# Will this change to a Trainium2 kernel pass its check?

The kernel runs 3 model parts in a row (internlm, longf, tinymoe) on the 8 cores of one Trainium2 chip. It is written with Tile and Bass and kept as a source tree under src/, which a build step joins into one file. The check builds it, runs it in the instruction-level simulator with the race detector on, and compares the outputs with a reference. The source before the change passes.

## The change

~~~diff
--- a/src/internlm/config.py
+++ b/src/internlm/config.py
@@ -13,7 +13,12 @@
 CHUNKS = 2
 ANGLE_PARTS = (range(1), range(1, TILES))
 READ = 768
-FAR = WIDTH - READ
-OWN = TILES * ROWS
-BANK = 512
+NEAR_COLUMNS = READ // 8
+FAR_COLUMNS = (WIDTH - READ) // 8
+BOTH = FAR_COLUMNS + NEAR_COLUMNS
+PACK = TILES * FAR_COLUMNS + NEAR_COLUMNS
+OWN = (TILES - 1) * ROWS
+BANK_OWNERS = 3
+def spot(i):
+    return slice(BOTH + (i - 1) * FAR_COLUMNS, BOTH + i * FAR_COLUMNS) if i else slice(0, BOTH)
 
--- a/src/internlm/loads.py
+++ b/src/internlm/loads.py
@@ -1,7 +1,7 @@
 import concourse.bass as bass
 from src.common.stream import Load
 from src.common.types import P
-from src.internlm.config import ANGLE_PARTS, CHUNKS, ROWS, STEPS, TILES, WEIGHTS
+from src.internlm.config import ANGLE_PARTS, CHUNKS, READ, ROWS, STEPS, TILES, WEIGHTS
 def projection_loads(k, plan, c, weights):
     size = STEPS // CHUNKS
     for w in weights:
@@ -26,7 +26,7 @@
     yield from x[3:]
 def output_loads(k, plan, core):
     yield Load(plan.w_o, plan.w_o[:], k.ins["internlm_w_o"][:, :].rearrange("(g p) n -> p g n", p=P))
-    for i in range(TILES):
-        mine = plan.x_rows[i * ROWS : (i + 1) * ROWS, :]
-        yield Load(plan.x_rows, mine, k.ins["internlm_x"][bass.ds(core * ROWS + i * P, ROWS), :])
+    for i in range(1, TILES):
+        mine = plan.x_rows[(i - 1) * ROWS : i * ROWS, :]
+        yield Load(plan.x_rows, mine, k.ins["internlm_x"][bass.ds(core * ROWS + i * P, ROWS), 0:READ])
 
--- a/src/internlm/output.py
+++ b/src/internlm/output.py
@@ -1,64 +1,64 @@
 from src.common import rows
 from src.common.evac import copy
 from src.common.first import on_first
+from src.common.norms import add_parts
 from src.common.pe import chain
-from src.common.types import CORES, ENGINE, F32, P
-from src.internlm.config import BANK, FAR, OWN, QUERIES, READ, ROWS, TILES, WIDTH
-NEAR = rows.columns(0, READ, READ // 2)
-def share(k, banks, plan, i, columns, out, engine):
+from src.common.types import ALU, CORES, ENGINE, F32, P
+from src.internlm.config import BANK_OWNERS, BOTH, FAR_COLUMNS, NEAR_COLUMNS, OWN, QUERIES, READ, ROWS, TILES, spot
+HALVES = rows.columns(0, READ, READ // 2)
+FAR, FIRST = slice(0, FAR_COLUMNS), slice(FAR_COLUMNS, BOTH)
+def share(k, banks, plan, i, columns):
     bank = banks.take("share", [P, columns.stop - columns.start], F32)
     chain(k.nc, bank[:], [(plan.mixed[i][:, g, :], plan.w_o[:, g, columns]) for g in range(QUERIES)])
-    copy(k.nc, engine, out, bank[:])
-def sums(k, banks, plan, tiles, columns, landings, out, engine):
-    count = len(tiles) * ROWS
-    bank = banks.take("sums", [count, columns.stop - columns.start], F32)
-    mine = k.consts.ident[:OWN, tiles[0] * ROWS : tiles[0] * ROWS + count]
-    shares = [(k.consts.owners(n, len(tiles)), landing) for n, landing in enumerate(landings)]
-    chain(k.nc, bank[:], [(mine, plan.x_rows[:, columns]), *shares])
-    copy(k.nc, engine, out, bank[:])
+    return bank[:]
 def near_part(k, link, plan, i):
     part = plan.near_part.take()
-    for columns, engine in zip(NEAR, ("act", "dve")):
-        share(k, k.parts, plan, i, columns, part[:, columns], engine)
+    for columns, engine in zip(HALVES, ("act", "dve")):
+        copy(k.nc, engine, part[:, columns], share(k, k.parts, plan, i, columns))
     rows.scatter(link, plan.near_parts[i][:], part[:])
 def near_sum(k, link, plan, i):
-    for columns, engine in zip(NEAR, ("act", "dve")):
-        sums(k, k.flips, plan, [i], columns, [plan.near_parts[i][:, columns]], plan.y_rows[i][:, columns], engine)
+    mine = k.consts.ident[:OWN, (i - 1) * ROWS : i * ROWS]
+    for columns, engine in zip(HALVES, ("act", "dve")):
+        bank = k.flips.take("sums", [ROWS, READ // 2], F32)
+        pairs = [(mine, plan.x_rows[:, columns]), (k.consts.owners(), plan.near_parts[i][:, columns])]
+        chain(k.nc, bank[:], pairs)
+        copy(k.nc, engine, plan.y_rows[i][:, columns], bank[:])
     rows.gather(link, plan.y_near[i][:], plan.y_rows[i][:])
-def first_far(i):
-    return READ if i else 0
-def far_part(k, link, plan, i):
-    first, part = first_far(i), plan.far_part.take()
-    for n, columns in enumerate(rows.columns(first, WIDTH, BANK)):
-        out = part[:, columns.start - first : columns.stop - first]
-        share(k, k.parts, plan, i, columns, out, ("act", "dve")[n % 2])
-    rows.scatter(link, plan.far_parts[i][:], part[:, : WIDTH - first])
-def far_sum(k, plan):
-    tiles = range(TILES)
-    for n, columns in enumerate(rows.columns(READ, WIDTH, BANK)):
-        landings = [plan.far_parts[i][:, columns.start - first_far(i) : columns.stop - first_far(i)] for i in tiles]
-        out = plan.y_far[:, columns.start - READ : columns.stop - READ]
-        sums(k, k.far, plan, tiles, columns, landings, out, ("act", "dve")[n % 2])
-    for columns, engine in zip(NEAR, ("act", "dve")):
-        sums(k, k.far, plan, [0], columns, [plan.far_parts[0][:, columns]], plan.y_first[:, columns], engine)
+def by_owners(columns, width, count):
+    for first in range(0, CORES, count):
+        owners = slice(first, min(first + count, CORES))
+        yield owners, slice(columns + owners.start * width, columns + owners.stop * width)
+def far_part(k, link, plan, i, engines=("act", "dve")):
+    part, n = plan.far_part.take(), 0
+    part = part[:] if i == 0 else part[:, :, FAR]
+    for width, first, count, mine in ((FAR_COLUMNS, READ, BANK_OWNERS, FAR), (NEAR_COLUMNS, 0, CORES // 2, FIRST))[: 2 if i == 0 else 1]:
+        for owners, columns in by_owners(first, width, count):
+            bank = share(k, k.parts, plan, i, columns)
+            copy(k.nc, engines[n % len(engines)], part[:, owners, mine], bank.rearrange("t (s c) -> t s c", c=width))
+            n += 1
+    link.scatter(plan.far_parts[i][:], part, "R t S c -> S t R c")
+def far_sum(k, plan, i):
+    out = plan.y_far[:, spot(i)]
+    add_parts(k.nc, out, plan.far_parts[i][:])
+    k.nc.vector.tensor_tensor(out, out, plan.x_far[:, spot(i)], ALU.add)
 def send_far(link, plan):
-    pairs = [(lambda rank: plan.far[rank, :, :], plan.y_far[:]), (lambda rank: plan.first[rank, :, :], plan.y_first[:])]
-    plan.landed = link.to_first([plan.far[:, :, :], plan.first[:, :, :]], pairs)
+    plan.landed = link.to_first([plan.far[:, :, :]], [(lambda rank: plan.far[rank, :, :], plan.y_far[:])])
 def store_near(k, plan, tiles):
     def store():
         for i in tiles:
             k.nc.sync.dma_start(out=k.outs[0][i * P : (i + 1) * P, 0:READ], in_=plan.y_near[i][:])
     on_first(k.tc, store)
 def store_far(k, link, plan):
-    out, queue = k.outs[0], k.nc.sync
-    def put(i, columns, own, others):
-        tile = out[i * P : (i + 1) * P, columns]
-        queue.dma_start(out=tile[0:ROWS, :], in_=own)
-        queue.dma_start(out=tile[ROWS:, :].rearrange("(r t) c -> r t c", t=ROWS), in_=others)
+    out, far = k.outs[0], plan.far[1:, :, :].rearrange("r p c -> p r c")
+    def others(rows, first, width):
+        return rows[:, first + width : first + CORES * width].rearrange("t (r c) -> t r c", c=width)
     def store():
+        queue = k.nc.sync
         for i in range(TILES):
-            mine = slice(i * ROWS, (i + 1) * ROWS)
-            put(i, slice(READ, WIDTH), plan.y_far[mine, :], plan.far[1:, mine, :])
-        put(0, slice(0, READ), plan.y_first[:], plan.first[1:, :, :])
+            tile = out[i * P : (i + 1) * P, :]
+            at = spot(i).start
+            for first, width, at in ((READ, FAR_COLUMNS, at), (0, NEAR_COLUMNS, at + FAR_COLUMNS))[: 1 if i else 2]:
+                queue.dma_start(out=tile[:, first : first + width], in_=plan.y_far[:, at : at + width])
+                queue.dma_start(out=others(tile, first, width), in_=far[:, :, at : at + width])
     link.collect([plan.landed], store, ENGINE.SP)
 
--- a/src/internlm/plan.py
+++ b/src/internlm/plan.py
@@ -1,33 +1,48 @@
 from src.common.arena import A, B, C, D, Ring
 from src.common.memory import GATHERED, WORK, WORK_END, X_OWN, Y_ALL
 from src.common.types import BF16, CORES, F32, P
-from src.internlm.config import ANGLE_PARTS, CHUNKS, FAR, HEAD, OWN, QUERIES, READ, ROWS, STEPS, TILES, TURNED, WEIGHTS, WIDTH
+from src.internlm.config import (
+    ANGLE_PARTS,
+    BOTH,
+    CHUNKS,
+    FAR_COLUMNS,
+    HEAD,
+    OWN,
+    PACK,
+    QUERIES,
+    READ,
+    ROWS,
+    STEPS,
+    TILES,
+    TURNED,
+    WEIGHTS,
+    WIDTH,
+)
 class Plan:
     def __init__(self, k):
         a = k.arena
         tiles = range(TILES)
-        self.x = [a.sbuf("x", [P, WIDTH], BF16, C + 4096 * i, "load-attn1") for i in tiles]
+        self.x = [a.sbuf("x", [P, WIDTH], BF16, C + 4096 * i, "load-attn2" if i == TILES - 1 else "load-attn1") for i in tiles]
         s, self.w = k.area(C + 20_480, C + 36_864), [[None] * len(WEIGHTS) for _ in range(CHUNKS)]
         for w in (1, 2, 0):
             for c in range(CHUNKS):
                 name, width = WEIGHTS[w]
-                self.w[c][w] = s.take(name, [P, STEPS // CHUNKS, width], BF16, "load-attn1" if w else "load-attn2")
+                self.w[c][w] = s.take(name, [P, STEPS // CHUNKS, width], BF16, "load-attn2")
         self.xT = Ring(a, "xT", [P, STEPS, P], BF16, A, 2, "attn1")
         s = k.area(GATHERED, D + 36_864)
         self.near_parts = {i: s.take("near_parts", [P, READ], BF16, "load-attn2") for i in tiles if i}
-        self.far_parts = [s.take("far_parts", [P, FAR if i else WIDTH], BF16, "load-crit2") for i in tiles]
+        self.far_parts = [s.take("far_parts", [P, CORES, FAR_COLUMNS if i else BOTH], BF16, "load-crit2") for i in tiles]
         self.w_o = s.take("w_o", [P, QUERIES, WIDTH], BF16, "load-crit2")
         s = k.area(Y_ALL, Y_ALL + 20_480)
         self.y_near = {i: s.take("y_near", [P, READ], BF16, "load-attn2") for i in tiles if i}
         self.y_rows = {i: s.take("y_rows", [ROWS, READ], BF16, "attn1-ffn2") for i in tiles if i}
-        self.x_rows = s.take("x_rows", [OWN, WIDTH], BF16, "load-crit2")
-        self.first_xT = a.sbuf("first_xT", [P, STEPS, P], BF16, s.at, "attn1-attn2")
-        self.y_far = s.take("y_far", [OWN, FAR], BF16, "crit2-moe")
-        self.y_first = s.take("y_first", [ROWS, READ], BF16, "crit2-moe")
-        self.far = k.nc.dram_tensor("far", [CORES, OWN, FAR], BF16)
-        self.first = k.nc.dram_tensor("first", [CORES, ROWS, READ], BF16)
+        self.x_rows = s.take("x_rows", [OWN, READ], BF16, "load-attn2")
+        self.x_far = s.take("x_far", [P, PACK], BF16, "load-moe")
+        self.y_far = s.take("y_far", [P, PACK], BF16, "crit2-moe")
+        self.far = k.nc.dram_tensor("far", [CORES, P, PACK], BF16)
+        self.first_xT = a.sbuf("first_xT", [P, STEPS, P], BF16, A + 8192, "attn1-attn2")
         self.near_part = Ring(a, "near_part", [P, READ], BF16, B + 33_792, 2, "attn1-attn2")
-        self.far_part = Ring(a, "far_part", [P, WIDTH], BF16, B + 25_600, 2, "proj1-attn2")
+        self.far_part = Ring(a, "far_part", [P, CORES, BOTH], BF16, B + 25_600, 2, "proj1-attn2")
         self.junk = Ring(a, "junk", [P, WIDTH], BF16, A + 24_576, 1, "load-attn1")
         self.xg = Ring(a, "xg", [P, WIDTH], BF16, A + 28_672, 2, "load-attn1")
         self.gain = a.sbuf("gain", [P, WIDTH], BF16, B + 25_600, "load-attn1")
--- a/src/internlm/tokens.py
+++ b/src/internlm/tokens.py
@@ -1,8 +1,9 @@
+import concourse.bass as bass
 from src.common.evac import copy
 from src.common.norms import inverse_root, mean_square
 from src.common.pe import flip
 from src.common.types import ALU, BF16, F32, P
-from src.internlm.config import EPS, STEPS, WIDTH
+from src.internlm.config import EPS, FAR_COLUMNS, NEAR_COLUMNS, READ, STEPS, WIDTH, spot
 HALF = STEPS // 2
 def spread_gain(k, plan):
     size = WIDTH // 4
@@ -13,10 +14,14 @@
 def scale_tokens(k, plan, i):
     plan.scaled[i] = plan.xg.take()
     k.nc.vector.tensor_tensor(plan.scaled[i][:], plan.x[i][:], plan.gain[:], ALU.mult)
-def statistics(k, plan, i):
+def statistics(k, plan, i, core):
     one = slice(i, i + 1)
     mean_square(k.nc, plan.mean_square[:, one], plan.x[i][:], WIDTH, plan.junk.take()[:])
     inverse_root(k.nc, plan.root[:, one], plan.mean_square[:, one], EPS, k.consts.half[:])
+    mine = plan.x_far[:, spot(i)]
+    k.nc.gpsimd.tensor_copy(mine[:, :FAR_COLUMNS], plan.x[i][:, bass.ds(core * FAR_COLUMNS + READ, FAR_COLUMNS)])
+    if i == 0:
+        k.nc.gpsimd.tensor_copy(mine[:, FAR_COLUMNS:], plan.x[i][:, bass.ds(core * NEAR_COLUMNS, NEAR_COLUMNS)])
 def flip_tokens(k, plan, i):
     xT = plan.flipped[i] = plan.xT.take() if i else plan.first_xT
     blocks = plan.scaled[i][:].rearrange("t (p s) -> t s p", s=STEPS)
--- a/src/longf/plan.py
+++ b/src/longf/plan.py
@@ -23,6 +23,7 @@
         self.small = s.ring("small2", [P, 4, HEADS], F32, 4, "attn2-crit2")
         self.qkv = s.take("qkv2", [P, TILES, QKV], BF16, "attn2-crit2")
         self.qkT = s.take("qk2T", [P, 2, TOKENS], BF16, "attn2-crit2")
+        self.near_mask = s.take("near_mask", [NEAR, NEAR_TILES * P], BF16, "attn2-crit2")
         s = k.area(WORK, WORK_END - 1760)
         self.mix = s.take("mix2", [P, TOKENS], BF16, "attn2-ffn2")
         self.mix_all = s.take("mix2_all", [P, CORES, OWN], BF16, "attn2-ffn2")
@@ -30,24 +31,24 @@
         self.scored, self.weighted, self.flipped = {}, {}, {}
     def _near(self, k):
         a = k.arena
-        s = k.area(LATE, LATE + 24_576)
+        s = k.area(LATE, LATE + 4096)
         self.xT = s.ring("x2T", [P, STEPS, P], BF16, 2, "attn2-crit2")
         self.near_mix = s.take("near_mix", [P, NEAR], BF16, "attn2-crit2")
-        self.near_mask = s.take("near_mask", [NEAR, NEAR_TILES * P], BF16, "attn2-crit2")
+        self.near_owners = s.take("near_owners", [NEAR, NEAR_OWN], BF16, "attn2-crit2")
         self.picks = [s.take("pick", [P, NEAR], BF16, "attn2-crit2") for _ in range(2)]
+        s = k.area(LATE + 4096, LATE + 8192)
         self.near_hidden = s.take("near_hidden", [P, HIDDEN_STEPS, NEAR], BF16, "crit2")
         self.near_midT = s.take("near_midT", [P, STEPS, NEAR], BF16, "crit2")
         self.near_part = s.take("near_part", [NEAR, WIDTH], BF16, "crit2")
-        self.near_rows = s.take("near_rows", [NEAR_OWN, WIDTH], BF16, "crit2")
-        self.near_owners = s.take("near_owners", [NEAR, NEAR_OWN], BF16, "attn2-crit2")
         s = k.area(D + 3520, D + 8192)
         self.near_mix_all = s.take("near_mix_all", [P, CORES, NEAR], BF16, "load-crit2")
         self.near_parts = s.take("near_parts", [NEAR, WIDTH], BF16, "load-crit2")
+        self.near_rows = s.take("near_rows", [NEAR_OWN, WIDTH], BF16, "crit2")
         self.near_out_rows = a.sbuf("near_out_rows", [NEAR, WIDTH], BF16, D, "load-crit2")
         s = k.area(D + 1536, D + 3520)
         self.norms = s.take("norms", [P, 2, HALF], BF16, "attn2-ffn2")
         self.params = s.take("params", [P, 2 * STEPS + 1, 8], F32, "attn2-ffn2")
-        s = k.area(WORK_END - 1760, WORK_END)
+        s = k.area(WORK_END - 1760, WORK_END - 128)
         self.scratch = s.ring("scratch2", [P, 24], F32, 2, "crit2-ffn2")
     def _own(self, k):
         s = k.area(X_OWN, Y_ALL)
--- a/src/schedule.py
+++ b/src/schedule.py
@@ -58,7 +58,7 @@
             qkv1.project(k, p, i, c, (0,), (i, c) == (0, 0), c == 1)
         return {
             "load_w_o": lambda: self.load(loads1.output_loads(k, p, self.core)),
-            "stats": lambda i: tokens1.statistics(k, p, i),
+            "stats": lambda i: tokens1.statistics(k, p, i, self.pool_core),
             "flip": lambda i: tokens1.flip_tokens(k, p, i),
             "spread_gain": lambda: tokens1.spread_gain(k, p),
             "scale": lambda i: tokens1.scale_tokens(k, p, i),
@@ -77,8 +77,8 @@
             "mix": lambda i: attention1.mix_values(k, p, i),
             "near_part": lambda i: output1.near_part(k, self.link, p, i),
             "near_sum": lambda i: output1.near_sum(k, self.link, p, i),
-            "far_part": lambda i: output1.far_part(k, self.link, p, i),
-            "far_sum": lambda: output1.far_sum(k, p),
+            "far_part": lambda i, *engines: output1.far_part(k, self.link, p, i, engines or ("act", "dve")),
+            "far_sum": lambda i: output1.far_sum(k, p, i),
             "send_far": lambda: output1.send_far(self.link, p),
             "store_near": lambda *tiles: output1.store_near(k, p, tiles),
             "store_far": lambda: output1.store_far(k, self.link, p),
@@ -87,7 +87,7 @@
         k, p = self.k, self.two
         def last_links():
             arrivals = (p.mix_all, p.midT_all, *p.parts, self.three.parts, self.three.y_all)
-            self.connect([*(t[:] for t in arrivals), self.one.far[:, :, :], self.one.first[:, :, :]], 8, "last")
+            self.connect([*(t[:] for t in arrivals), self.one.far[:, :, :]], 8, "last")
         group = attention2.near_group()
         tile = attention2.tile_group
         near_steps = (
--- a/src/score.py
+++ b/src/score.py
@@ -68,31 +68,32 @@
 load_lift = step("load_lift")
 load_lower = step("load_lower")
 INTERNLM = (
-    spread_gain(), wake(20), scale(0), flip(0), stats(0), load_w_o(), load_biases(), load_rows(), load_lift(1),
+    spread_gain(), wake(20), scale(0), flip(0), stats(0), load_w_o(), load_biases(), load_rows(), load_lift(1, 0),
     kv(0, 0), scale(1), flip(1), stats(1), kv(0, 1), turn_key(), scale(2), load_heads(),
-    kv(1, 0), kv(1, 1), flip_key(), flip(2), stats(2), q(1, 0), q(1, 1), scale(3), turn(1),
-    kv(2, 0), flip(3), stats(3), kv(2, 1), flip_heads(1), q(2, 0), weigh(1), q(2, 1), scale(4), turn(2), late_consts(),
-    kv(3, 0), flip_weights(1), kv(3, 1), flip_heads(2), mix(1), q(3, 0), weigh(2), q(3, 1), turn(3), near_part(1), stats(4),
-    flip(4), flip_weights(2), kv(4, 0), flip_heads(3), mix(2), weigh(3), kv(4, 1), near_part(2), q(4, 0), q(4, 1),
-    flip_weights(3), turn(4), mix(3), flip_heads(4), near_part(3),
+    kv(1, 0), kv(1, 1), flip_key(), flip(2), stats(2), q(1, 0), q(1, 1), scale(3), turn(1), kv(2, 0),
+    flip(3), stats(3), kv(2, 1), flip_heads(1), q(2, 0), begin_weights(1), q(2, 1), end_weights(1), turn(2),
+    kv(3, 0), late_consts(), kv(3, 1), flip_weights(1), q(3, 0), flip_heads(2), mix(1), q(3, 1), begin_weights(2), turn(3), near_part(1),
+    end_weights(2), flip_heads(3), begin_weights(3), flip_weights(2), q(0, 0), mix(2), end_weights(3), near_part(2), q(0, 1),
+    flip_weights(3), mix(3), near_part(3), scale(4), turn_query(),
 )
 CROSSING = (
-    near_sum(1), near_sum(2), near_sum(3), mark_sent(1), load_lift(0, 0, after=1), near_consts(), flip2(0), project2(0), flip2(1),
-    flip_heads2(0), project2(1), flip_heads2(1), begin_weights(4), flip2(2), project2(2), end_weights(4), flip_heads2(2),
+    near_sum(1), near_sum(2), stats(4), flip(4), near_sum(3), mark_sent(1), load_lift(1, 1, after=1), load_lift(0, 1), near_consts(),
+    flip2(0), project2(0), flip2(1), flip_heads2(0), project2(1), flip_heads2(1), flip2(2), project2(2), flip_heads2(2),
 )
 LONGF = (
-    near_attend(0), near(0), near_attend(1), flip_weights(4), near_attend(2), mix(4), near_attend(3), mark_sent(2),
-    load_lift(0, 1, after=2), load_lower(0),
-    near_part(4), q(0, 0), q(0, 1), turn_query(), flip_rows(), flip_query(), far_part(1),
-    near(1), near(2), far_part(2), near_sum(4), near(3), near(4), near(5), near(6),
-    weigh(0), far_part(3), flip_weights(0), mix(0), flip2(3), project2(3), load_small(),
-    near(7), mark_sent(3), load_lift(2, after=3), flip_heads2(3), far_part(4), far_part(0), weigh2(0), weigh2(1), load_own(), widen_gain(),
+    near_attend(0), near_attend(1), near(0), near_attend(2), near_attend(3), mark_sent(2), load_lower(0, after=2),
+    kv(4, 0), kv(4, 1), q(4, 0), flip_rows(), flip_query(),
+    near(1), q(4, 1), near(2), far_part(1, "act"), near(3), near(4), near(5), near(6),
+    turn(4), flip_heads(4), far_part(2),
+    near(7), mark_sent(3), load_lift(0, 0, after=3), load_small(),
+    begin_weights(4), far_part(3), end_weights(4), flip_weights(4), weigh(0), mix(4), near_part(4), flip_weights(0), mix(0), widen_gain(),
 )
 TINYMOE = (
-    flip3(), far_sum(), links(), flip_weights2(0), mix2(0), weigh2(2), flip_weights2(1), lift(0, 0), mix2(1), lift(0, 1),
-    flip_weights2(2),
-    weigh2(3), mix2(2), lift(0, 2), lift(0, 3), flip_weights2(3), mix2(3), own(0), load_lower(1), load_lift(3),
-    load_lower(2), lift(1, 0), scales(), send_far(), lift(1, 1), lift(1, 2), factors(), gate(0), lift(1, 3), gate(1),
+    flip3(), near_sum(4), lift(0, 0), far_part(4), lift(0, 1), far_part(0), load_lift(2), lift(0, 2), flip2(3), project2(3),
+    far_sum(1), far_sum(2), flip_heads2(3), lift(0, 3), weigh2(0), weigh2(1), flip_weights2(0), mix2(0), far_sum(3),
+    flip_weights2(1), mix2(1), lift(1, 0), weigh2(2), far_sum(4), lift(1, 1), flip_weights2(2), mix2(2), weigh2(3), far_sum(0), load_own(), links(),
+    lift(1, 2), flip_weights2(3), mix2(3), own(0), load_lower(1), load_lift(3),
+    load_lower(2), scales(), send_far(), lift(1, 3), factors(), gate(0), gate(1),
     spread_norm(0), spread_norm(1), lower(0), lift(2, 0), lift(2, 1), own(1), lift(2, 2), lift(2, 3), own(2), mark_sent(6),
     load_lift(4, after=6), load_lower(3), load_lower(4), gate(2), lower(1), expert(3), own_lift(0), own_lift(1), own_lift(2),
     own_lower(0), own_lower(1), own_lower(2), own(3), own_lower(3), own_lower(4), own_lower(5), own(4),
--- a/src/tinymoe/plan.py
+++ b/src/tinymoe/plan.py
@@ -4,7 +4,7 @@
 from src.tinymoe.config import COLUMNS, EXPERTS, HIDDEN, HIDDEN_STEPS, SOURCE_WIDTH, STEPS, TOKENS, WIDTH
 MATRIX = 12_288
 PLACES = (
-    (A, "proj1-moe", A + 2 * MATRIX, "attn2-moe"),
+    (A, "crit2-moe", A + 2 * MATRIX, "attn2-moe"),
     (B, "load-moe", B + 2 * MATRIX, "crit2-moe"),
     (C + MATRIX, "ffn2-moe", C, "moe"),
     (A, "moe2", A + 2 * MATRIX, "moe2"),
@@ -33,6 +33,7 @@
         self.yT = d.take("yT", [P, source, TOKENS], BF16, "moe-moe2")
         self.squares = d.take("squares", [P, source, TOKENS], BF16, "moe")
         self.hidden = k.area(D, D + 1536).ring("hidden3", [P, HIDDEN_STEPS, TOKENS], BF16, 2, "moe-moe2")
+        s = k.area(WORK_END - 128, WORK_END)
         self.gain_raw = s.take("gain3", [P, STEPS // 2, 2], BF16, "attn2-moe2")
         self.gain = s.take("gain3_wide", [P, STEPS // 2, 2], F32, "attn2-moe2")
         self.gates = s.take("gates", [TOKENS, EXPERTS], BF16, "attn2-moe2")
~~~

## Review

The diff moves expert matrix A in src/tinymoe/plan.py from proj1-moe to crit2-moe and puts first_xT at A + 8192 for attn1-attn2. Which offsets and lifetimes do the PLACES hold?

~~~text
$ cat -n src/tinymoe/plan.py | sed -n '1,60p'
1	from src.common.arena import A, B, C, D
2	from src.common.memory import GATHERED, WORK, WORK_END
3	from src.common.types import BF16, CORES, F32, P
4	from src.tinymoe.config import COLUMNS, EXPERTS, HIDDEN, HIDDEN_STEPS, SOURCE_WIDTH, STEPS, TOKENS, WIDTH
5	MATRIX = 12_288
6	PLACES = (
7	    (A, "proj1-moe", A + 2 * MATRIX, "attn2-moe"),
8	    (B, "load-moe", B + 2 * MATRIX, "crit2-moe"),
9	    (C + MATRIX, "ffn2-moe", C, "moe"),
10	    (A, "moe2", A + 2 * MATRIX, "moe2"),
11	    (B, "moe2", B + 2 * MATRIX, "moe2"),
12	)
13	class Plan:
14	    def __init__(self, k):
15	        a = k.arena
16	        self.gate, self.up, self.down = [], [], []
17	        for lift, lift_life, lower, lower_life in PLACES:
18	            self.gate.append(a.sbuf("gate", [P, STEPS, HIDDEN], BF16, lift, lift_life))
19	            self.up.append(a.sbuf("up", [P, STEPS, HIDDEN], BF16, lift + MATRIX, lift_life))
20	            self.down.append(a.sbuf("down", [P, HIDDEN_STEPS, WIDTH], BF16, lower, lower_life))
21	        s = k.area(WORK + 2048, WORK_END - 1760)
22	        self.gated = s.ring("gated", [P, HIDDEN_STEPS, TOKENS], F32, 2, "moe-moe2")
23	        self.lifted = s.ring("lifted", [P, HIDDEN_STEPS, TOKENS], F32, 2, "moe-moe2")
24	        self.hT = s.take("hT", [P, STEPS, TOKENS], BF16, "moe-moe2")
25	        self.root = s.take("root3", [P, TOKENS], F32, "moe-moe2")
26	        self.factor = s.take("factor", [P, EXPERTS, TOKENS], F32, "moe-moe2")
27	        source = SOURCE_WIDTH // P
28	        d = k.area(D + 3520, GATHERED)
29	        self.scale = d.take("scale3", [TOKENS, 1], F32, "moe")
30	        self.high = d.take("high", [TOKENS, 1], BF16, "moe")
31	        self.low = d.take("low", [TOKENS, 1], F32, "moe")
32	        self.scales = d.take("scales", [TOKENS, 2, TOKENS], BF16, "moe")
33	        self.yT = d.take("yT", [P, source, TOKENS], BF16, "moe-moe2")
34	        self.squares = d.take("squares", [P, source, TOKENS], BF16, "moe")
35	        self.hidden = k.area(D, D + 1536).ring("hidden3", [P, HIDDEN_STEPS, TOKENS], BF16, 2, "moe-moe2")
36	        self.gain_raw = s.take("gain3", [P, STEPS // 2, 2], BF16, "attn2-moe2")
37	        self.gain = s.take("gain3_wide", [P, STEPS // 2, 2], F32, "attn2-moe2")
38	        self.gates = s.take("gates", [TOKENS, EXPERTS], BF16, "attn2-moe2")
39	        s = k.area(GATHERED, GATHERED + 10_240)
40	        self.parts = s.take("parts3", [TOKENS, CORES, COLUMNS], BF16, "ffn2-out")
41	        self.y_all = s.take("y3_all", [TOKENS, CORES, COLUMNS], BF16, "ffn2-out")
42	        self.total = s.take("total3", [TOKENS, COLUMNS], BF16, "ffn2-out")
43	        self.part = a.sbuf("part3", [TOKENS, WIDTH], BF16, C, "moe2-out")
~~~

PLACES lines 6-12 show A holding gate and up of the first place over two matrices of 12288, and down of it at A + 24576 for attn2-moe. The longf plan hunks shrink LATE areas to 4096 and move near_mask, near_rows and near_owners. Which bytes and lifetimes do these tiles have, and do the areas still hold them?

~~~text
$ cat -n src/longf/plan.py | sed -n '1,75p'
1	from src.common.arena import D
2	from src.common.memory import BIASES, EARLY, GATHERED, LATE, WEIGHTS2, WORK, WORK_END, X_OWN, Y_ALL
3	from src.common.types import BF16, CORES, F32, P
4	from src.longf.config import HALF, HEADS, HIDDEN_STEPS, NEAR, NEAR_OWN, NEAR_TILES, OWN, QKV, ROWS, STEPS, TILES, TOKENS, WIDTH
5	class Plan:
6	    def __init__(self, k):
7	        a = k.arena
8	        s = k.area(WEIGHTS2, X_OWN)
9	        self.w_qkv = s.take("w2_qkv", [P, STEPS, QKV], BF16, "load-attn2")
10	        self.w_o = s.take("w2_o", [P, STEPS, WIDTH], BF16, "load-ffn2")
11	        self.w_up = s.take("w2_up", [P, STEPS, HIDDEN_STEPS * P], BF16, "load-ffn2")
12	        self.w_down = s.take("w2_down", [P, HIDDEN_STEPS, WIDTH], BF16, "load-ffn2")
13	        s = k.area(BIASES, WORK)
14	        self.rows = s.take("rows", [ROWS, WIDTH], BF16, "load-ffn2")
15	        self.b_up = s.take("b_up", [HIDDEN_STEPS, P], BF16, "load-ffn2")
16	        self._attention(k)
17	        self._near(k)
18	        self._own(k)
19	    def _attention(self, k):
20	        s = k.area(EARLY, LATE)
21	        self.weights = s.ring("weights2", [P, 3, P], BF16, 4, "attn2-crit2")
22	        self.weightsT = s.ring("weights2T", [P, 3, P], BF16, 4, "attn2-crit2")
23	        self.small = s.ring("small2", [P, 4, HEADS], F32, 4, "attn2-crit2")
24	        self.qkv = s.take("qkv2", [P, TILES, QKV], BF16, "attn2-crit2")
25	        self.qkT = s.take("qk2T", [P, 2, TOKENS], BF16, "attn2-crit2")
26	        s = k.area(WORK, WORK_END - 1760)
27	        self.mix = s.take("mix2", [P, TOKENS], BF16, "attn2-ffn2")
28	        self.mix_all = s.take("mix2_all", [P, CORES, OWN], BF16, "attn2-ffn2")
29	        self.near_wide = s.take("near_wide", [NEAR, WIDTH], BF16, "crit2")
30	        self.scored, self.weighted, self.flipped = {}, {}, {}
31	    def _near(self, k):
32	        a = k.arena
33	        s = k.area(LATE, LATE + 24_576)
34	        self.xT = s.ring("x2T", [P, STEPS, P], BF16, 2, "attn2-crit2")
35	        self.near_mix = s.take("near_mix", [P, NEAR], BF16, "attn2-crit2")
36	        self.near_mask = s.take("near_mask", [NEAR, NEAR_TILES * P], BF16, "attn2-crit2")
37	        self.picks = [s.take("pick", [P, NEAR], BF16, "attn2-crit2") for _ in range(2)]
38	        self.near_hidden = s.take("near_hidden", [P, HIDDEN_STEPS, NEAR], BF16, "crit2")
39	        self.near_midT = s.take("near_midT", [P, STEPS, NEAR], BF16, "crit2")
40	        self.near_part = s.take("near_part", [NEAR, WIDTH], BF16, "crit2")
41	        self.near_rows = s.take("near_rows", [NEAR_OWN, WIDTH], BF16, "crit2")
42	        self.near_owners = s.take("near_owners", [NEAR, NEAR_OWN], BF16, "attn2-crit2")
43	        s = k.area(D + 3520, D + 8192)
44	        self.near_mix_all = s.take("near_mix_all", [P, CORES, NEAR], BF16, "load-crit2")
45	        self.near_parts = s.take("near_parts", [NEAR, WIDTH], BF16, "load-crit2")
46	        self.near_out_rows = a.sbuf("near_out_rows", [NEAR, WIDTH], BF16, D, "load-crit2")
47	        s = k.area(D + 1536, D + 3520)
48	        self.norms = s.take("norms", [P, 2, HALF], BF16, "attn2-ffn2")
49	        self.params = s.take("params", [P, 2 * STEPS + 1, 8], F32, "attn2-ffn2")
50	        s = k.area(WORK_END - 1760, WORK_END)
51	        self.scratch = s.ring("scratch2", [P, 24], F32, 2, "crit2-ffn2")
52	    def _own(self, k):
53	        s = k.area(X_OWN, Y_ALL)
54	        self.total = s.take("total2", [P, STEPS, OWN], BF16, "ffn2")
55	        self.midT = s.take("mid2T", [P, STEPS, OWN], BF16, "ffn2")
56	        s = k.area(WEIGHTS2, WEIGHTS2 + 4608)
57	        self.hidden = s.take("hidden2", [P, HIDDEN_STEPS, TOKENS], BF16, "ffn2-out")
58	        self.wide = s.take("wide2", [P, HALF], BF16, "ffn2-out")
59	        self.y = s.take("y2", [P, HALF], BF16, "ffn2-out")
60	        s = k.area(WEIGHTS2 + 4608, WEIGHTS2 + 13_824)
61	        self.part = [s.take("part2", [P, CORES, STEPS // 2, OWN], BF16, "moe") for _ in range(2)]
62	        s = k.area(GATHERED + 12_288, GATHERED + 20_480)
63	        self.midT_all = s.take("mid2T_all", [P, CORES, STEPS, OWN], BF16, "ffn2")
64	        self.x_own = s.take("x2_own", [P, HALF], BF16, "ffn2")
65	        self.eighth = s.take("b_down_eighth", [P, STEPS], F32, "ffn2")
66	        s = k.area(D + 28_672, D + 36_864)
67	        self.parts = [s.take("parts2", [P, CORES, STEPS // 2 * OWN], BF16, "ffn2") for _ in range(2)]
~~~

Lines 20-51 take tiles from EARLY, LATE and WORK_END areas with lives such as attn2-crit2 and crit2; LATE and EARLY come from src/common/memory.py by line 2. What are their values?

~~~text
$ cat -n src/common/memory.py | sed -n '1,40p'
1	from src.common.arena import C, D, END
2	from src.common.program import CONSTANTS_END
3	WEIGHTS2 = CONSTANTS_END
4	X_OWN = WEIGHTS2 + 23_040
5	Y_ALL = X_OWN + 2560
6	BIASES = Y_ALL + 5 * 4096
7	WORK = BIASES + 1792
8	WORK_END = END
9	EARLY = C
10	LATE = C + 12_288
11	GATHERED = D + 8192
~~~

The plans place tiles with lives such as crit2-moe through k.arena; line 1 of src/tinymoe/plan.py imports A, B, C and D from src/common/arena.py. How does the arena check overlaps of bytes and lives?

~~~text
$ cat -n src/common/arena.py | sed -n '1,80p'
1	from math import prod
2	from src.common.types import BYTES
3	SLOT = 36_864
4	A, B, C, D = (n * SLOT for n in range(4))
5	SMALL = 4 * SLOT
6	END = 212_800
7	BANK = 2048
8	PHASES = ("load", "attn1", "proj1", "attn2", "crit2", "ffn2", "moe", "moe2", "out")
9	def size_of(shape, dtype):
10	    return -(-prod(shape[1:]) * BYTES[dtype] // 32) * 32
11	class Arena:
12	    def __init__(self, tc, stack):
13	        self.pool = stack.enter_context(tc.sbuf_pool(name="arena", bufs=1))
14	        self.banks = stack.enter_context(tc.psum_pool(name="banks", bufs=1))
15	        self.spots = []
16	        self.count = 0
17	    def fresh(self, name):
18	        self.count += 1
19	        return f"{name}_{self.count}"
20	    def claim(self, name, at, size, life):
21	        first, last = (PHASES.index(x) for x in (life.split("-") * 2)[:2])
22	        assert at % 32 == 0 and at + size <= END, (name, at, size)
23	        for other, lo, hi, since, until in self.spots:
24	            clash = at < hi and lo < at + size and first <= until and since <= last
25	            assert not clash, f"{name} and {other} share bytes"
26	        self.spots.append((name, at, at + size, first, last))
27	    def put(self, name, shape, dtype, at):
28	        label = self.fresh(name)
29	        return self.pool.tile(list(shape), dtype, name=label, tag=label, offset=at)
30	    def sbuf(self, name, shape, dtype, at, life):
31	        self.claim(name, at, size_of(shape, dtype), life)
32	        return self.put(name, shape, dtype, at)
33	    def psum(self, name, shape, dtype, bank):
34	        assert bank + -(-prod(shape[1:]) * BYTES[dtype] // BANK) <= 8, name
35	        label = self.fresh(name)
36	        return self.banks.tile(list(shape), dtype, name=label, tag=label, offset=bank * BANK)
37	class Area:
38	    def __init__(self, arena, start, end):
39	        self.arena, self.at, self.end = arena, start, end
40	    def _room(self, name, shape, dtype, count=1):
41	        at = self.at
42	        self.at += size_of(shape, dtype) * count
43	        assert self.at <= self.end, f"{name} ends at {self.at}, past {self.end}"
44	        return at
45	    def take(self, name, shape, dtype, life):
46	        return self.arena.sbuf(name, shape, dtype, self._room(name, shape, dtype), life)
47	    def ring(self, name, shape, dtype, count, life):
48	        return Ring(self.arena, name, shape, dtype, self._room(name, shape, dtype, count), count, life)
49	class Banks:
50	    def __init__(self, arena, banks, width=1):
51	        self.arena, self.places, self.turn = arena, banks[::width], 0
52	    def take(self, name, shape, dtype):
53	        bank = self.places[self.turn % len(self.places)]
54	        self.turn += 1
55	        return self.arena.psum(name, shape, dtype, bank)
56	class Ring:
57	    def __init__(self, arena, name, shape, dtype, at, count, life):
58	        self.arena, self.name, self.shape, self.dtype, self.at, self.count, self.turn = arena, name, list(shape), dtype, at, count, 0
59	        self.size = size_of(shape, dtype)
60	        arena.claim(name, at, self.size * count, life)
61	    def take(self):
62	        at = self.at + self.size * (self.turn % self.count)
63	        self.turn += 1
64	        return self.arena.put(self.name, self.shape, self.dtype, at)
~~~

memory.py lines 9-10 put EARLY at C and LATE at C + 12288, and arena.py lines 20-26 compare declared phases, not the order of steps; line 64 makes a ring tile at each take. The x2T ring (longf plan line 34) thus starts at the bytes of gate of place 2 (C + MATRIX). TINYMOE now lists load_lift(2) before flip2(3). Which tiles does flip2 take and write?

~~~text
$ cat -n src/longf/tokens.py | sed -n '1,40p'
1	from src.common.evac import copy
2	from src.common.pe import cut, flip
3	from src.common.types import BF16, P
4	from src.longf.config import FIRST_TILE, STEPS, TILES
5	def rows_of(before, j):
6	    return before.y_near[FIRST_TILE + j][:]
7	def flip_tokens(k, plan, before, j):
8	    plan.flipped[j] = plan.xT.take()
9	    bank = k.flips.take("flip", [P, STEPS, P], BF16)
10	    flip(k.nc, bank, cut(rows_of(before, j)), k.consts.ident)
11	    copy(k.nc, "act" if j == TILES - 1 else "dve", plan.flipped[j][:], bank[:])
~~~

The longf tokens file is where the flip tile is made, and the order of load_lift(2) against flip2(3) decides the hazard of shared bytes at LATE. Where do src files define load_lift and flip2?

~~~text
$ grep -rnE 'load_lift|"flip2|flip2\(|\"load_lower|lift_loads|\.gate\b|\.up\b|\"project2|pool_core|def load\b|def run|TILES =|STEPS =|tile_scope|add_parts|load_lift\(2' src
src/tinymoe/tokens.py:7:SOURCE_STEPS = SOURCE_WIDTH // P
src/tinymoe/experts.py:14:    lift_matrix(k, plan, (plan.gate, plan.up)[which][x], sums[which], (2 * half, 2 * half + 1))
src/tinymoe/config.py:6:STEPS = WIDTH // 128
src/tinymoe/config.py:7:HIDDEN_STEPS = HIDDEN // 128
src/tinymoe/output.py:2:from src.common.norms import add_parts
src/tinymoe/output.py:11:    add_parts(k.nc, plan.total[:], plan.parts[:])
src/tinymoe/plan.py:16:        self.gate, self.up, self.down = [], [], []
src/tinymoe/plan.py:18:            self.gate.append(a.sbuf("gate", [P, STEPS, HIDDEN], BF16, lift, lift_life))
src/tinymoe/plan.py:19:            self.up.append(a.sbuf("up", [P, STEPS, HIDDEN], BF16, lift + MATRIX, lift_life))
src/tinymoe/loads.py:12:def lift_loads(k, plan, x, which):
src/tinymoe/loads.py:13:    for name, tile in [(("gate", plan.gate[x]), ("up", plan.up[x]))[n] for n in which]:
src/tinymoe/pipeline.py:13:        matrices = (plan.gate[x], plan.up[x])
src/score.py:35:flip2 = step("flip2")
src/score.py:36:project2 = step("project2")
src/score.py:68:load_lift = step("load_lift")
src/score.py:69:load_lower = step("load_lower")
src/score.py:71:    spread_gain(), wake(20), scale(0), flip(0), stats(0), load_w_o(), load_biases(), load_rows(), load_lift(1),
src/score.py:80:    near_sum(1), near_sum(2), near_sum(3), mark_sent(1), load_lift(0, 0, after=1), near_consts(), flip2(0), project2(0), flip2(1),
src/score.py:81:    flip_heads2(0), project2(1), flip_heads2(1), begin_weights(4), flip2(2), project2(2), end_weights(4), flip_heads2(2),
src/score.py:85:    load_lift(0, 1, after=2), load_lower(0),
src/score.py:88:    weigh(0), far_part(3), flip_weights(0), mix(0), flip2(3), project2(3), load_small(),
src/score.py:89:    near(7), mark_sent(3), load_lift(2, after=3), flip_heads2(3), far_part(4), far_part(0), weigh2(0), weigh2(1), load_own(), widen_gain(),
src/score.py:94:    weigh2(3), mix2(2), lift(0, 2), lift(0, 3), flip_weights2(3), mix2(3), own(0), load_lower(1), load_lift(3),
src/score.py:97:    load_lift(4, after=6), load_lower(3), load_lower(4), gate(2), lower(1), expert(3), own_lift(0), own_lift(1), own_lift(2),
src/schedule.py:41:    def load(self, loads):
src/schedule.py:45:        self.core, self.pool_core = self.k.nc.sync.partition_id(), self.k.nc.gpsimd.partition_id()
src/schedule.py:129:            "flip2": lambda j: tokens2.flip_tokens(k, p, self.one, j),
src/schedule.py:130:            "project2": lambda j: qkv2.project(k, p, j),
src/schedule.py:133:            "load_heads": lambda: self.load(loads2.head_loads(k, p, self.pool_core)),
src/schedule.py:153:            hidden[x] = experts3.gate(k, p, x, sums[x])
src/schedule.py:173:            "load_lift": lambda x, *which: self.load(loads3.lift_loads(k, p, x, which or (0, 1))),
src/schedule.py:174:            "load_lower": lambda x: self.load(loads3.lower_loads(k, p, x)),
src/schedule.py:185:def run(tc, ins, outs, stack):
src/internlm/config.py:4:TILES = TOKENS // 128
src/internlm/config.py:9:STEPS = WIDTH // 128
src/internlm/attention.py:6:BANK_TILES = 4
src/common/stream.py:15:    def load(self, loads, mark=None):
src/common/norms.py:38:def add_parts(nc, out, parts):
src/longf/config.py:3:TILES = TOKENS // 128
src/longf/config.py:7:STEPS = WIDTH // 128
(45 lines in all)
~~~

flip2(3) takes a new x2T tile (line 8) and copies into it (line 11); the score has load_lift(2) ahead of it after the change, whereas the old LONGF line 88 precedes line 89. Schedule line 173 loads place 2 through self.load. What does self.load do with after, and are steps emitted in score order?

~~~text
$ cat -n src/schedule.py | sed -n '1,58p'
1	from contextlib import ExitStack
2	from src import score
3	from src.common.exchange import exchange
4	from src.common.pe import keep_warm
5	from src.common.program import Program
6	from src.common.types import ENGINE, F32, P
7	from src.internlm import attention as attention1
8	from src.internlm import loads as loads1
9	from src.internlm import output as output1
10	from src.internlm import qkv as qkv1
11	from src.internlm import tokens as tokens1
12	from src.internlm.plan import Plan as Plan1
13	from src.longf import attention as attention2
14	from src.longf import loads as loads2
15	from src.longf import near, own
16	from src.longf import params as params2
17	from src.longf import qkv as qkv2
18	from src.longf import tokens as tokens2
19	from src.longf.plan import Plan as Plan2
20	from src.tinymoe import experts as experts3
21	from src.tinymoe import loads as loads3
22	from src.tinymoe import output as output3
23	from src.tinymoe import tokens as tokens3
24	from src.tinymoe.pipeline import Pipeline
25	from src.tinymoe.plan import Plan as Plan3
26	LATER_SENDS = 8
27	class Schedule:
28	    def __init__(self, k):
29	        self.k = k
30	        self.one, self.two, self.three = Plan1(k), Plan2(k), Plan3(k)
31	        self.links = ExitStack()
32	        self.link = self.mark = None
33	        self.steps = self.internlm() | self.longf() | self.tinymoe()
34	    def connect(self, outs, sends, stream=None, spare=0):
35	        self.links.close()
36	        self.link = self.links.enter_context(exchange(self.k.tc, outs, sends, stream, spare))
37	    def play(self, steps):
38	        for step in steps:
39	            self.mark = step.after
40	            self.steps[step.name](*step.numbers)
41	    def load(self, loads):
42	        self.k.stream.load(loads, self.mark)
43	    def begin(self):
44	        self.load(loads1.first_loads(self.k, self.one))
45	        self.core, self.pool_core = self.k.nc.sync.partition_id(), self.k.nc.gpsimd.partition_id()
46	        one, two = self.one, self.two
47	        arrivals = (*one.near_parts.values(), *one.y_near.values(), *one.far_parts, two.near_mix_all, two.near_parts, two.near_out_rows)
48	        self.connect([t[:] for t in arrivals], len(arrivals), spare=LATER_SENDS)
49	    def internlm(self):
50	        k, p = self.k, self.one
51	        def kv(i, c):
52	            if c == 0:
53	                qkv1.open_bank(k, p, i)
54	            qkv1.project(k, p, i, c, (1, 2), c == 0, (i, c) == (0, 1))
55	        def q(i, c):
56	            if (i, c) == (0, 0):
57	                qkv1.open_bank(k, p, i)
58	            qkv1.project(k, p, i, c, (0,), (i, c) == (0, 0), c == 1)
~~~

arena.py lines 27-29 create each SBUF tile with its own tag and an explicit offset, so the x2T tile of flip2(3), in slot 1 of the ring, is made over gate of place 2 after the load was issued. How does the library treat a new pool tile whose offset overlaps an earlier tile: does it wait for a release, or does it forget the old one?

~~~text
$ grep -rnE 'offset.*overlap|overlap.*(tile|slot|offset)|explicit offset|manual offset|offset=' docs
(library or docs, not printed)
~~~

Play lines 37-40 emit steps in score order. The docs grep pointed to lines 48-65 of docs/trainium-docs/programming-models/02-tile.md, the page on tile offsets, where a first write gets waits on earlier tiles of the same bytes. What happens there when an older tile is read again after the newer one was written?

~~~text
$ cat -n docs/trainium-docs/programming-models/02-tile.md | sed -n '46,68p'
(library or docs, not printed)
~~~

Schedule lines 41-42 hand loads and the after mark to k.stream.load, which the src grep placed at src/common/stream.py line 15. Does that stream emit its DMAs at once in score order, or later, so that load_lift(2) could land behind the copies of flip2(3)?

~~~text
$ cat -n src/common/stream.py | sed -n '1,60p'
1	from dataclasses import dataclass
2	from itertools import cycle, groupby
3	from typing import Any
4	@dataclass(frozen=True)
5	class Load:
6	    tile: Any
7	    out: Any
8	    src: Any
9	    queue: str = "sync"
10	class Stream:
11	    def __init__(self, tc, marks, ring=12, soft=3):
12	        self.tc, self.nc, self.marks, self.count = tc, tc.nc, marks, 0
13	        self.hard = cycle([tc.alloc_semaphore(f"stream_{n}") for n in range(ring)])
14	        self.soft = cycle([tc.alloc_semaphore(f"soft_{n}") for n in range(soft)])
15	    def load(self, loads, mark=None):
16	        for _, group in groupby(loads, key=lambda load: id(load.tile)):
17	            group = [(next(self.soft if load.queue == "gpsimd" else self.hard), load) for load in group]
18	            self.count += 1
19	            with self.tc.tile_critical(name=f"load_{self.count}", done={(sem, 16): [load.tile] for sem, load in group}):
20	                if mark is not None:
21	                    self.marks.hold(getattr(self.nc, group[0][1].queue), mark)
22	                for sem, load in group:
23	                    getattr(self.nc, load.queue).dma_start(out=load.out, in_=load.src).then_inc(sem, 16)
~~~

The docs page says the first write of a tile placed with offset= waits for the last use of earlier-written tiles on those bytes; stream.py lines 19-23 emit the DMA at its step, with no later deferral. Does the kernel use manual_schedule, and which constants size the x2T ring and the near_mask, near_mix and gain areas?

~~~text
$ grep -rnE 'manual_schedule|^(NEAR|NEAR_OWN|NEAR_TILES|QKV|HEADS|HIDDEN|EXPERTS|WIDTH|TOKENS|QUERIES|OWN|FIRST_TILE)\b.*=|no_reorder|priority' src
src/tinymoe/config.py:1:TOKENS = 96
src/tinymoe/config.py:2:WIDTH = 1536
src/tinymoe/config.py:4:EXPERTS = 5
src/tinymoe/config.py:5:HIDDEN = 512
src/schedule.py:186:    with tc.manual_schedule():
src/internlm/config.py:2:TOKENS = 640
src/internlm/config.py:3:WIDTH = 2048
src/internlm/config.py:8:QUERIES = 2
src/internlm/config.py:11:QKV = (QUERIES + 2) * HEAD
src/internlm/config.py:17:OWN = TILES * ROWS
src/internlm/output.py:7:NEAR = rows.columns(0, READ, READ // 2)
src/longf/config.py:1:TOKENS = 512
src/longf/config.py:2:WIDTH = 768
src/longf/config.py:5:HEADS = 2
src/longf/config.py:8:QKV = 3 * HEADS * HEAD
src/longf/config.py:9:HIDDEN = 3072
src/longf/config.py:11:OWN = TOKENS // 8
src/longf/config.py:17:FIRST_TILE = 1
src/longf/config.py:18:NEAR = 96
src/longf/config.py:19:NEAR_TILES = 3
src/longf/config.py:20:NEAR_OWN = NEAR // 8
~~~

The grep of src for load_lift named src/tinymoe/experts.py line 14 as the code that picks gate or up of a place, and the offsets page makes the last use of gate of place 2 decisive. Do the lift(2, n) steps read gate[2] on the PE?

~~~text
$ cat -n src/tinymoe/experts.py | sed -n '1,30p'
1	from src.common.pe import chain
2	from src.common.types import ALU, F32, FN, P
3	from src.tinymoe.config import BANK_COLUMNS, EXPERTS, HIDDEN_STEPS, SOURCE_WIDTH, STEPS, TOKENS, WIDTH
4	def lift_banks(k, count=2):
5	    return [k.lifts.take("lift", [P, HIDDEN_STEPS, TOKENS], F32) for _ in range(count)]
6	def lift_matrix(k, plan, w, bank, steps):
7	    for f in steps:
8	        last = chain(k.nc, bank[:, f, :], [(w[:, s, f * P : (f + 1) * P], plan.hT[:, s, :]) for s in range(STEPS)])
9	    return last
10	def lift(k, plan, x, quarter, sums):
11	    which, half = divmod(quarter, 2)
12	    if half == 0:
13	        sums += lift_banks(k, 1)
14	    lift_matrix(k, plan, (plan.gate, plan.up)[which][x], sums[which], (2 * half, 2 * half + 1))
15	def gate(k, plan, x, sums):
16	    nc = k.nc
17	    gated, lifted, hidden = plan.gated.take(), plan.lifted.take(), plan.hidden.take()
18	    wide = [P, HIDDEN_STEPS, TOKENS]
19	    nc.vector.tensor_tensor(gated[:], sums[0][:], plan.root[:].unsqueeze(1).to_broadcast(wide), ALU.mult)
20	    nc.scalar.activation(gated[:], gated[:], FN.Silu)
21	    nc.vector.tensor_tensor(lifted[:], sums[1][:], plan.factor[:, x, :].unsqueeze(1).to_broadcast(wide), ALU.mult)
22	    nc.vector.tensor_tensor(hidden[:], gated[:], lifted[:], ALU.mult)
23	    return hidden
24	def lower(k, plan, x, hidden, sums):
25	    if x == EXPERTS - 1:
26	        for c, bank in enumerate(sums):
27	            residual(k, plan, c, bank)
28	    for c, bank in enumerate(sums):
29	        for f in range(HIDDEN_STEPS):
30	            columns = plan.down[x][:, f, c * BANK_COLUMNS : (c + 1) * BANK_COLUMNS]
~~~

Manual scheduling is on (schedule line 186), and lift reads gate[2] when lift(2, 0) runs (experts line 14). Longf WIDTH is 768, so x2T takes 6 * 128 * 2 = 1536 bytes per slot from LATE, which equals C + 12288, the start of gate[2]. What does the check report for the changed kernel?

## Verdict

1. The change moves load_lift(2) ahead of flip2(3) and project2(3) in TINYMOE. Before, LONGF had flip2(3) and project2(3) in line 88 and load_lift(2, after=3) in line 89.
2. Bytes: gate[2] is at C + 12288 (tinymoe plan lines 5 and 9). LATE is C + 12288 (memory line 10) and the x2T ring begins there with two slots of 1536 bytes. Slot 1, taken by the fourth flip, covers C + 13824 to C + 15360, inside the 12288 bytes of gate[2].
3. The arena compares declared phases: ffn2-moe against attn2-crit2 passes, whatever the step order.
4. Tile makes the first write of a tile placed with offset= wait for the last use of earlier-written tiles on those bytes (offsets page, lines 48-58). Before, gate[2] waited for project2(3). Now the load writes gate[2] first, so the copy of flip2(3) waits for the last lift(2, n) that reads gate[2]. Those matmuls come later in the score, and, under manual scheduling, likely behind the project2(3) matmuls on the same PE, which read x2T. This closes a cycle.
5. Closed by sizes: LATE holds 3072 + 192 + 32 + 384 = 3680 of 4096; D + 3520 holds 1536 * 3 = 4608 of 4672; the gain area holds 32 + 64 + 32 = 128.
6. Still open: send counts of the links, the semaphore marks, the room of EARLY and the x_far arithmetic. None outweighs step 4.

Forecast: deadlock.

## The check

~~~text
tile_stack_internlm_longf_tinymoe.py: 40 modules, 1549 lines
E   concourse.bass_interp.DeadlockException: Deadlock detected!
E   Tile x2_own_84_194 (needed by I-1862, InstDMACopy from src/longf/loads.py:31) is waiting for a slot of tag 'x2_own_84' (without tag= or offset=, a tile's tag is its name) of pool 'arena' (bufs=1); live tiles on the bytes of that tag's free slots: far_parts_27_137.
E   Tile x2T_308_1611 (needed by I-1619, InstTensorCopy from src/common/evac.py:4) is waiting for a slot of tag 'x2T_308' (without tag= or offset=, a tile's tag is its name) of pool 'arena' (bufs=1); live tiles on the bytes of that tag's free slots: gate_94_204.
E   Tile mid2T_all_83_193 (needed by I-1871, InstRemoteDMABroadcastHostgenTriggerAnt from src/common/exchange.py:24) is waiting for a slot of tag 'mid2T_all_83' (without tag= or offset=, a tile's tag is its name) of pool 'arena' (bufs=1); live tiles on the bytes of that tag's free slots: far_parts_26_136, far_parts_27_137.
E   If tiles on the same bytes must be live at the same time, give one of them other bytes, for example with offset= or a larger ring window.
Core 0 deadlocked waiting for tile slot x2_own_84_194 (space=SB, bytes=98304, tag=Some("x2_own_84_arena_97")) in I-1862
Core 0 deadlocked waiting for tile slot x2T_308_1611 (space=SB, bytes=196608, tag=Some("x2T_308_arena_97")) in I-1619
Core 0 deadlocked waiting for tile slot mid2T_all_83_193 (space=SB, bytes=786432, tag=Some("mid2T_all_83_arena_97")) in I-1871
(cores stuck: [0]; every core's waits and its program are in check.log)
1 failed
~~~

## Finding the cause

The check reported a deadlock: an x2T tile waits for bytes of a gate tile, and x2_own and mid2T_all wait for far_parts. The open point on room in EARLY did not stop the build. What do the exact lines of the TINYMOE list say, and do the load_own and far_sum steps stand behind flip2(3)?

~~~text
$ cat -n src/score.py | sed -n '70,106p'
70	INTERNLM = (
71	    spread_gain(), wake(20), scale(0), flip(0), stats(0), load_w_o(), load_biases(), load_rows(), load_lift(1, 0),
72	    kv(0, 0), scale(1), flip(1), stats(1), kv(0, 1), turn_key(), scale(2), load_heads(),
73	    kv(1, 0), kv(1, 1), flip_key(), flip(2), stats(2), q(1, 0), q(1, 1), scale(3), turn(1), kv(2, 0),
74	    flip(3), stats(3), kv(2, 1), flip_heads(1), q(2, 0), begin_weights(1), q(2, 1), end_weights(1), turn(2),
75	    kv(3, 0), late_consts(), kv(3, 1), flip_weights(1), q(3, 0), flip_heads(2), mix(1), q(3, 1), begin_weights(2), turn(3), near_part(1),
76	    end_weights(2), flip_heads(3), begin_weights(3), flip_weights(2), q(0, 0), mix(2), end_weights(3), near_part(2), q(0, 1),
77	    flip_weights(3), mix(3), near_part(3), scale(4), turn_query(),
78	)
79	CROSSING = (
80	    near_sum(1), near_sum(2), stats(4), flip(4), near_sum(3), mark_sent(1), load_lift(1, 1, after=1), load_lift(0, 1), near_consts(),
81	    flip2(0), project2(0), flip2(1), flip_heads2(0), project2(1), flip_heads2(1), flip2(2), project2(2), flip_heads2(2),
82	)
83	LONGF = (
84	    near_attend(0), near_attend(1), near(0), near_attend(2), near_attend(3), mark_sent(2), load_lower(0, after=2),
85	    kv(4, 0), kv(4, 1), q(4, 0), flip_rows(), flip_query(),
86	    near(1), q(4, 1), near(2), far_part(1, "act"), near(3), near(4), near(5), near(6),
87	    turn(4), flip_heads(4), far_part(2),
88	    near(7), mark_sent(3), load_lift(0, 0, after=3), load_small(),
89	    begin_weights(4), far_part(3), end_weights(4), flip_weights(4), weigh(0), mix(4), near_part(4), flip_weights(0), mix(0), widen_gain(),
90	)
91	TINYMOE = (
92	    flip3(), near_sum(4), lift(0, 0), far_part(4), lift(0, 1), far_part(0), load_lift(2), lift(0, 2), flip2(3), project2(3),
93	    far_sum(1), far_sum(2), flip_heads2(3), lift(0, 3), weigh2(0), weigh2(1), flip_weights2(0), mix2(0), far_sum(3),
94	    flip_weights2(1), mix2(1), lift(1, 0), weigh2(2), far_sum(4), lift(1, 1), flip_weights2(2), mix2(2), weigh2(3), far_sum(0), load_own(), links(),
95	    lift(1, 2), flip_weights2(3), mix2(3), own(0), load_lower(1), load_lift(3),
96	    load_lower(2), scales(), send_far(), lift(1, 3), factors(), gate(0), gate(1),
97	    spread_norm(0), spread_norm(1), lower(0), lift(2, 0), lift(2, 1), own(1), lift(2, 2), lift(2, 3), own(2), mark_sent(6),
98	    load_lift(4, after=6), load_lower(3), load_lower(4), gate(2), lower(1), expert(3), own_lift(0), own_lift(1), own_lift(2),
99	    own_lower(0), own_lower(1), own_lower(2), own(3), own_lower(3), own_lower(4), own_lower(5), own(4),
100	    store_near(1, 2, 3, 4), store_far(), expert(4), own(5), lower(4), finish(0), own(6), own(7), finish(1), finish(2),
101	)
~~~

The message names gate_94_204 and x2T_308_1611 as the pair on shared bytes, while far_parts_27 blocks x2_own. Which waits does check.log list for the instructions that read those tiles?

~~~text
$ grep -rnE 'gate_94|x2T_308|far_parts_2[67]_|I-1619|I-1862' check.log
2:Core 0, ins I-1622, InstMatmult from src/common/pe.py:6 deadlocked waiting for instruction I-1619, InstTensorCopy from src/common/evac.py:4 to complete in instruction I-1622
3:Core 0, ins I-1623, InstMatmult from src/common/pe.py:6 deadlocked waiting for instruction I-1619, InstTensorCopy from src/common/evac.py:4 to complete in instruction I-1623
5:Core 0, ins I-1624, InstMatmult from src/common/pe.py:6 deadlocked waiting for instruction I-1619, InstTensorCopy from src/common/evac.py:4 to complete in instruction I-1624
7:Core 0, ins I-1625, InstMatmult from src/common/pe.py:6 deadlocked waiting for instruction I-1619, InstTensorCopy from src/common/evac.py:4 to complete in instruction I-1625
9:Core 0, ins I-1626, InstMatmult from src/common/pe.py:6 deadlocked waiting for instruction I-1619, InstTensorCopy from src/common/evac.py:4 to complete in instruction I-1626
11:Core 0, ins I-1627, InstMatmult from src/common/pe.py:6 deadlocked waiting for instruction I-1619, InstTensorCopy from src/common/evac.py:4 to complete in instruction I-1627
14:Core 0, ins I-1628, InstTensorCopy from src/common/evac.py:4 deadlocked waiting for instruction I-1619, InstTensorCopy from src/common/evac.py:4 to start in instruction I-1628
446:Core 0, ins I-1863, InstDMACopy from src/longf/loads.py:31 deadlocked waiting for instruction I-1862, InstDMACopy from src/longf/loads.py:31 to start in instruction I-1863
952:Core 0, ins I-2210, InstMatmult from src/longf/own.py:11 deadlocked waiting for instruction I-1862, InstDMACopy from src/longf/loads.py:31 to complete in instruction I-2210
2675:Core 0, ins I-3584, BassTilePoolBoundary (release boundary of pool banks) from src/main.py:10 deadlocked waiting for instruction I-1619, InstTensorCopy from src/common/evac.py:4 to complete in instruction I-3584
3277:Core 0, ins I-3585, BassTilePoolBoundary (release boundary of pool arena) from src/main.py:10 deadlocked waiting for instruction I-1619, InstTensorCopy from src/common/evac.py:4 to complete in instruction I-3585
3398:Core 0, ins I-3585, BassTilePoolBoundary (release boundary of pool arena) from src/main.py:10 deadlocked waiting for instruction I-1862, InstDMACopy from src/longf/loads.py:31 to complete in instruction I-3585
4618:Core 0, ins I-3869, BassTileRelease from test_sim_stack_internlm_longf_tinymoe.py::865 deadlocked waiting for instruction I-1862, InstDMACopy from src/longf/loads.py:31 to complete in instruction I-3869
5558:Core 0, ins I-3920, BassTileRelease from test_sim_stack_internlm_longf_tinymoe.py::865 deadlocked waiting for instruction I-1862, InstDMACopy from src/longf/loads.py:31 to complete in instruction I-3920
6443:Core 0, ins I-4144, BassTileRelease from test_sim_stack_internlm_longf_tinymoe.py::865 deadlocked waiting for instruction I-1619, InstTensorCopy from src/common/evac.py:4 to complete in instruction I-4144
[cut]
~~~

A cure by moving load_lift(2), which has no after= on line 92, depends on the last reads of the tiles at LATE. Where do the tiles at LATE get their last reads?

~~~text
$ grep -rnE 'near_mix\b|near_owners|plan\.picks|near_hidden|near_midT|plan\.near_part\b|near_rows|plan\.flipped\[j\]|plan\.xT' src/longf
src/longf/tokens.py:8:    plan.flipped[j] = plan.xT.take()
src/longf/tokens.py:11:    copy(k.nc, "act" if j == TILES - 1 else "dve", plan.flipped[j][:], bank[:])
src/longf/near.py:13:    for n, pick in enumerate(plan.picks):
src/longf/near.py:19:    k.consts.spread_owners(plan.near_owners[:])
src/longf/near.py:28:    wide_chain(k, out, [bias, *((pick[:], rows_of(before, n)) for n, pick in enumerate(plan.picks))], True, False)
src/longf/near.py:45:            scale_and_shift(k.nc, engine, plan.near_midT[:, s, :], bank[:, n, :], gain, bias)
src/longf/near.py:47:    bank = k.sums.take("near_hidden", [P, HIDDEN_STEPS, NEAR], F32)
src/longf/near.py:51:        pairs = [(plan.w_up[:, s, f * P : (f + 1) * P], plan.near_midT[:, s, :]) for s in range(STEPS)]
src/longf/near.py:53:    k.nc.scalar.activation(plan.near_hidden[:], bank[:], FN.Gelu_apprx_tanh)
src/longf/near.py:59:        chain(k.nc, out[h][:, n * P : (n + 1) * P], [(plan.near_midT[:, s, :], k.consts.eighth[:])], start=False, stop=False)
src/longf/near.py:61:    pairs = [(plan.near_hidden[:, f, :], plan.w_down[:, f, :]) for f in range(HIDDEN_STEPS)]
src/longf/near.py:64:        copy(k.nc, engine, plan.near_part[:, HALVES[h]], plan.near_down[h][:])
src/longf/near.py:65:    rows.scatter(link, plan.near_parts[:], plan.near_part[:])
src/longf/near.py:68:    wide_chain(k, out, [(plan.near_owners[:], plan.near_parts[:])], True, True)
src/longf/near.py:69:    norm_rows(k, plan, plan.near_rows[:], out)
src/longf/near.py:70:    rows.gather(link, plan.near_out_rows[:], plan.near_rows[:])
src/longf/plan.py:36:        self.near_mix = s.take("near_mix", [P, NEAR], BF16, "attn2-crit2")
src/longf/plan.py:37:        self.near_owners = s.take("near_owners", [NEAR, NEAR_OWN], BF16, "attn2-crit2")
src/longf/plan.py:40:        self.near_hidden = s.take("near_hidden", [P, HIDDEN_STEPS, NEAR], BF16, "crit2")
src/longf/plan.py:41:        self.near_midT = s.take("near_midT", [P, STEPS, NEAR], BF16, "crit2")
src/longf/plan.py:46:        self.near_rows = s.take("near_rows", [NEAR_OWN, WIDTH], BF16, "crit2")
src/longf/attention.py:61:    link.gather(plan.near_mix_all[:], plan.near_mix[:], "R e t -> S e R t")
src/longf/qkv.py:9:    chain(k.nc, out[:], [bias, *((plan.flipped[j][:, s, :], plan.w_qkv[:, s, :]) for s in range(STEPS))])
~~~

The list shows load_lift(2) on line 92 ahead of flip2(3) and project2(3); far_sum(3), far_sum(4) and load_own stand behind them. check.log names I-1619, the ACT copy, which matmuls await; longf qkv line 9 reads the flipped tile. Does the check pass with the load moved behind project2(3)?

The check names x2T_308 waiting for bytes of the live tile gate_94, with matmuls from src/common/pe.py line 6 waiting for the copy I-1619. The change put load_lift(2) on line 92 of src/score.py ahead of flip2(3) and project2(3). The load writes gate[2] at C + 12288, where LATE and the x2T ring begin. The copy of flip2(3) then waits for the last read of gate[2], in the lift(2, n) steps of line 97. Those stand behind project2(3), whose matmuls (src/longf/qkv.py line 9) need that copy, so the waits close a cycle. The waits of x2_own and mid2T_all on far_parts are likely consequences: far_sum(3) and far_sum(4) stand later, on lines 93 and 94.

~~~diff
--- a/src/score.py
+++ b/src/score.py
@@ -89,7 +89,7 @@
     begin_weights(4), far_part(3), end_weights(4), flip_weights(4), weigh(0), mix(4), near_part(4), flip_weights(0), mix(0), widen_gain(),
 )
 TINYMOE = (
-    flip3(), near_sum(4), lift(0, 0), far_part(4), lift(0, 1), far_part(0), load_lift(2), lift(0, 2), flip2(3), project2(3),
+    flip3(), near_sum(4), lift(0, 0), far_part(4), lift(0, 1), far_part(0), lift(0, 2), flip2(3), project2(3), load_lift(2),
     far_sum(1), far_sum(2), flip_heads2(3), lift(0, 3), weigh2(0), weigh2(1), flip_weights2(0), mix2(0), far_sum(3),
     flip_weights2(1), mix2(1), lift(1, 0), weigh2(2), far_sum(4), lift(1, 1), flip_weights2(2), mix2(2), weigh2(3), far_sum(0), load_own(), links(),
     lift(1, 2), flip_weights2(3), mix2(3), own(0), load_lower(1), load_lift(3),
~~~

The build likely schedules without a cycle, since the load of gate[2] now waits for the reads of x2T by project2(3), which stand earlier. The outputs likely agree with the reference and the check passes, with send counts and marks as the remaining risk.

~~~text
tile_stack_internlm_longf_tinymoe.py: 40 modules, 1549 lines
E   concourse.bass_interp.DeadlockException: Deadlock detected!
E   Tile x2_own_84_194 (needed by I-1862, InstDMACopy from src/longf/loads.py:31) is waiting for a slot of tag 'x2_own_84' (without tag= or offset=, a tile's tag is its name) of pool 'arena' (bufs=1); live tiles on the bytes of that tag's free slots: far_parts_27_137.
E   Tile score2_333_1770 (needed by I-1771, InstMatmult from src/longf/attention.py:26) is waiting for a slot of tag 'score2_333' (without tag= or offset=, a tile's tag is its name) of pool 'banks' (bufs=1); live tiles on the bytes of that tag's free slots: lift_332_1745.
E   Tile mid2T_all_83_193 (needed by I-1871, InstRemoteDMABroadcastHostgenTriggerAnt from src/common/exchange.py:24) is waiting for a slot of tag 'mid2T_all_83' (without tag= or offset=, a tile's tag is its name) of pool 'arena' (bufs=1); live tiles on the bytes of that tag's free slots: far_parts_27_137.
E   If tiles on the same bytes must be live at the same time, give one of them other bytes, for example with offset= or a larger ring window.
Core 0 deadlocked waiting for tile slot x2_own_84_194 (space=SB, bytes=98304, tag=Some("x2_own_84_arena_97")) in I-1862
Core 0 deadlocked waiting for tile slot score2_333_1770 (space=PSUM, bytes=262144, tag=Some("score2_333_banks_100")) in I-1771
Core 0 deadlocked waiting for tile slot mid2T_all_83_193 (space=SB, bytes=786432, tag=Some("mid2T_all_83_arena_97")) in I-1871
(cores stuck: [0]; every core's waits and its program are in check.log)
1 failed
~~~

The first cycle's x2T wait is gone from the output, and a PSUM wait remains: score2 of src/longf/attention.py line 26 waits for the bank of a lift tile. Which banks do k.lifts, k.parts, k.flips and the pool of score2 cover in src?

~~~text
$ grep -rnE 'Banks\(|banks\(|k\.(scores|lifts|mixes|weights|flips|parts|sums|far|lowers|accumulate|queries|pairs|tail)\b.*take|\.take\("|self\.(lifts|scores|flips|parts|sums|far) ?=' src
src/tinymoe/tokens.py:10:        bank, mine = k.flips.take("flip", [P, SOURCE_STEPS // 2, TOKENS], BF16), range(b, SOURCE_STEPS, 2)
src/tinymoe/tokens.py:21:    total = k.sums.take("squares", [TOKENS, 1], F32)
src/tinymoe/tokens.py:32:    root = k.sums.take("root", [P, TOKENS], F32)
src/tinymoe/tokens.py:35:    factor = k.sums.take("factor", [P, EXPERTS, TOKENS], F32)
src/tinymoe/experts.py:4:def lift_banks(k, count=2):
src/tinymoe/experts.py:5:    return [k.lifts.take("lift", [P, HIDDEN_STEPS, TOKENS], F32) for _ in range(count)]
src/tinymoe/experts.py:13:        sums += lift_banks(k, 1)
src/tinymoe/experts.py:40:def output_banks(k):
src/tinymoe/plan.py:24:        self.hT = s.take("hT", [P, STEPS, TOKENS], BF16, "moe-moe2")
src/tinymoe/plan.py:25:        self.root = s.take("root3", [P, TOKENS], F32, "moe-moe2")
src/tinymoe/plan.py:26:        self.factor = s.take("factor", [P, EXPERTS, TOKENS], F32, "moe-moe2")
src/tinymoe/plan.py:29:        self.scale = d.take("scale3", [TOKENS, 1], F32, "moe")
src/tinymoe/plan.py:30:        self.high = d.take("high", [TOKENS, 1], BF16, "moe")
src/tinymoe/plan.py:31:        self.low = d.take("low", [TOKENS, 1], F32, "moe")
src/tinymoe/plan.py:32:        self.scales = d.take("scales", [TOKENS, 2, TOKENS], BF16, "moe")
src/tinymoe/plan.py:33:        self.yT = d.take("yT", [P, source, TOKENS], BF16, "moe-moe2")
src/tinymoe/plan.py:34:        self.squares = d.take("squares", [P, source, TOKENS], BF16, "moe")
src/tinymoe/plan.py:37:        self.gain_raw = s.take("gain3", [P, STEPS // 2, 2], BF16, "attn2-moe2")
src/tinymoe/plan.py:38:        self.gain = s.take("gain3_wide", [P, STEPS // 2, 2], F32, "attn2-moe2")
src/tinymoe/plan.py:39:        self.gates = s.take("gates", [TOKENS, EXPERTS], BF16, "attn2-moe2")
src/tinymoe/plan.py:41:        self.parts = s.take("parts3", [TOKENS, CORES, COLUMNS], BF16, "ffn2-out")
src/tinymoe/plan.py:42:        self.y_all = s.take("y3_all", [TOKENS, CORES, COLUMNS], BF16, "ffn2-out")
src/tinymoe/plan.py:43:        self.total = s.take("total3", [TOKENS, COLUMNS], BF16, "ffn2-out")
src/tinymoe/pipeline.py:12:        banks, gated, lifted, hidden = lift_banks(k), plan.gated.take(), plan.lifted.take(), plan.hidden.take()
src/schedule.py:124:            "wake": lambda n: keep_warm(k.nc, k.flips.take("warm", [P, P], F32)[:], k.consts.ident[:], n),
src/schedule.py:159:                self.sums = experts3.output_banks(k)
src/internlm/tokens.py:11:        columns, bank = slice(n * size, (n + 1) * size), k.spread.take("gain", [P, size], F32)
src/internlm/tokens.py:29:        bank = k.flips.take("flip", [P, HALF, P], BF16)
src/internlm/output.py:11:    bank = banks.take("share", [P, columns.stop - columns.start], F32)
src/internlm/output.py:22:        bank = k.flips.take("sums", [ROWS, READ // 2], F32)
src/internlm/plan.py:33:        self.near_parts = {i: s.take("near_parts", [P, READ], BF16, "load-attn2") for i in tiles if i}
src/internlm/plan.py:34:        self.far_parts = [s.take("far_parts", [P, CORES, FAR_COLUMNS if i else BOTH], BF16, "load-crit2") for i in tiles]
src/internlm/plan.py:35:        self.w_o = s.take("w_o", [P, QUERIES, WIDTH], BF16, "load-crit2")
src/internlm/plan.py:37:        self.y_near = {i: s.take("y_near", [P, READ], BF16, "load-attn2") for i in tiles if i}
src/internlm/plan.py:38:        self.y_rows = {i: s.take("y_rows", [ROWS, READ], BF16, "attn1-ffn2") for i in tiles if i}
src/internlm/plan.py:39:        self.x_rows = s.take("x_rows", [OWN, READ], BF16, "load-attn2")
src/internlm/plan.py:40:        self.x_far = s.take("x_far", [P, PACK], BF16, "load-moe")
src/internlm/plan.py:41:        self.y_far = s.take("y_far", [P, PACK], BF16, "crit2-moe")
src/internlm/plan.py:42:        self.far = k.nc.dram_tensor("far", [CORES, P, PACK], BF16)
src/internlm/plan.py:54:        self.root = s.take("root", [P, TILES], F32, "load-attn1")
(118 lines in all)
~~~

Which instructions use lift_332_1745 and score2_333_1770?

~~~text
$ grep -rnE '^.{0,20}I-1[67][0-9]+:.*(lift_3|score2_3|x2T|far_part_|y_far)|Found sink' check.log
(884 lines in all)
~~~

The src grep was cut before the bank maps, so the banks of k.lifts and k.scores are still unknown. Where in src/common does the program map its bank pools?

~~~text
$ grep -rnE 'Banks|range\(8\)|lifts|scores' src/common
src/common/arena.py:49:class Banks:
src/common/program.py:1:from src.common.arena import END, SMALL, Area, Arena, Banks
src/common/program.py:13:        self.flips = Banks(self.arena, [0, 1])
src/common/program.py:14:        self.spread = Banks(self.arena, [2, 3, 4, 5])
src/common/program.py:15:        self.pairs = Banks(self.arena, [2, 3])
src/common/program.py:16:        self.wide = Banks(self.arena, [2, 3, 4, 5], width=2)
src/common/program.py:17:        self.turns = Banks(self.arena, [5, 4])
src/common/program.py:18:        self.mixes = Banks(self.arena, [5])
src/common/program.py:19:        self.heads = Banks(self.arena, [6, 7])
src/common/program.py:20:        self.parts = Banks(self.arena, [4, 5])
src/common/program.py:21:        self.far = Banks(self.arena, [6, 7])
src/common/program.py:22:        self.near = Banks(self.arena, [2, 3])
src/common/program.py:23:        self.scores = Banks(self.arena, [4, 5, 0, 1, 4, 5, 4, 5, 4, 5])
src/common/program.py:24:        self.sums = Banks(self.arena, [6, 7])
src/common/program.py:25:        self.lifts = Banks(self.arena, [2, 3, 4, 5])
src/common/program.py:26:        self.lone = Banks(self.arena, [0])
src/common/program.py:27:        self.own = Banks(self.arena, [0, 4, 5])
src/common/softmax.py:2:def exponents(nc, weights, scores, scale, small):
src/common/softmax.py:3:    for n, score in enumerate(scores):
src/common/softmax.py:13:def softmax(nc, weights, scores, scale, small):
src/common/softmax.py:14:    exponents(nc, weights, scores, scale, small)
~~~

The deadlock names the matmul at src/longf/attention.py line 26 and the tile score2; a bank map alone does not say when it is taken. Which pool gives score2, and how many banks does it take?

~~~text
$ cat -n src/longf/attention.py | sed -n '1,65p'
1	from dataclasses import dataclass
2	from src.common.evac import copy
3	from src.common.pe import chain, flip
4	from src.common.softmax import softmax
5	from src.common.types import BF16, CORES, F32, P
6	from src.longf.config import HEAD, HEADS, NEAR, NEAR_TILES, SCALE, TILES
7	@dataclass(frozen=True)
8	class Group:
9	    queries: slice
10	    count: int
11	    keys: range
12	def near_group():
13	    return Group(slice(1, 2 * NEAR, 2), NEAR, range(NEAR_TILES))
14	def tile_group(j):
15	    return Group(slice(j * P, (j + 1) * P), P, range(max(0, j - 1), min(TILES, j + 2)))
16	def masks(k, plan, group):
17	    if group.count == NEAR:
18	        return [(0, plan.near_mask)]
19	    own = group.queries.start // P
20	    return [(n * P, k.consts.since if key < own else k.consts.upto) for n, key in enumerate(group.keys) if key != own]
21	def score(k, plan, group, h):
22	    width = len(group.keys) * P
23	    out = k.scores.take("score2", [group.count, width], F32)
24	    mine = slice(h * HEAD, (h + 1) * HEAD)
25	    keys = plan.qkT[mine, 1, group.keys[0] * P : (group.keys[-1] + 1) * P]
26	    k.nc.tensor.matmul(out[:], lhsT=plan.qkT[mine, 0, group.queries], rhs=keys, start=True, stop=False)
27	    adds = masks(k, plan, group)
28	    for last, (at, mask) in enumerate(adds, 1):
29	        pair = (k.consts.ident[: group.count, : group.count], mask[:])
30	        chain(k.nc, out[:, at : at + mask.shape[-1]], [pair], start=False, stop=last == len(adds))
31	    return out
32	def score_heads(k, plan, group):
33	    plan.scored[group] = [score(k, plan, group, h)[:] for h in range(HEADS)]
34	def soften(k, plan, group):
35	    tiles = plan.weighted[group] = [plan.weights.take() for _ in range(HEADS)]
36	    flat = [t[: group.count].rearrange("t j r -> t (j r)")[:, : len(group.keys) * P] for t in tiles]
37	    softmax(k.nc, flat, plan.scored[group], SCALE, plan.small.take()[: group.count])
38	def weigh(k, plan, group):
39	    score_heads(k, plan, group)
40	    soften(k, plan, group)
41	def flip_weights(k, plan, group):
42	    turned = []
43	    for h, engine in enumerate(("dve", "act")):
44	        bank = k.flips.take("flip", [P, len(group.keys), group.count], BF16)
45	        weights = plan.weighted[group][h]
46	        flip(k.nc, bank, [weights[: group.count, n, :] for n in range(len(group.keys))], k.consts.ident)
47	        turned.append(plan.weightsT.take())
48	        copy(k.nc, engine, turned[h][:, : len(group.keys), : group.count], bank[:])
49	    plan.weighted[group] = turned
50	def mix_values(k, plan, group, out):
51	    sums = k.sums.take("mix2", [P, group.count], F32)
52	    for h in range(HEADS):
53	        at = 2 * HEADS * HEAD + h * HEAD
54	        turned = plan.weighted[group][h]
55	        pairs = [(plan.qkv[:, key, at : at + HEAD], turned[:, n, : group.count]) for n, key in enumerate(group.keys)]
56	        chain(k.nc, sums[h * HEAD : (h + 1) * HEAD, :], pairs)
57	    copy(k.nc, "act", out, sums[:] if group.count == NEAR else sums[:].rearrange("e (s t) -> e s t", s=CORES))
58	def owned(plan, j):
59	    return plan.mix[:].rearrange("e (s j t) -> e s j t", s=CORES, j=TILES)[:, :, j, :]
60	def gather_near(link, plan):
61	    link.gather(plan.near_mix_all[:], plan.near_mix[:], "R e t -> S e R t")
62	def scatter_own(link, plan):
63	    link.scatter(plan.mix_all[:], plan.mix[:], "R e (S t) -> S e R t")
~~~

The lift steps take their own bank when half is zero (experts lines 12-13) and the gate step frees them (lines 15-22). Which step definitions in src/schedule.py keep the sums of places, and what do weigh2, lift and gate take?

~~~text
$ cat -n src/schedule.py | sed -n '112,186p'
112	            lambda: own.gather_mid(k, self.link, p),
113	            lambda: own.scatter_parts(self.link, p, 0),
114	            lambda: own.scatter_parts(self.link, p, 1),
115	            lambda: own.add(k, p),
116	            lambda: own.finish(k, p),
117	            lambda: own.send(self.link, p),
118	        )
119	        return {
120	            "mark": lambda n: k.marks.pass_by(k.nc.tensor, n),
121	            "mark_sent": lambda n: k.marks.pass_by(k.nc.gpsimd, n),
122	            "hold_sends": lambda n: k.marks.hold_sends(n),
123	            "late_consts": lambda: k.consts.late(),
124	            "wake": lambda n: keep_warm(k.nc, k.flips.take("warm", [P, P], F32)[:], k.consts.ident[:], n),
125	            "warm": lambda n, bank=0: keep_warm(k.nc, k.arena.psum("warm", [P, 512], F32, bank)[:], p.w_o[:, 0, 0:512], 2 * n),
126	            "near_consts": lambda: near.constants(k, p),
127	            "flip_rows": lambda: params2.flip_rows(k, p),
128	            "spread_norm": lambda n: own.spread_norm(k, p, n),
129	            "flip2": lambda j: tokens2.flip_tokens(k, p, self.one, j),
130	            "project2": lambda j: qkv2.project(k, p, j),
131	            "flip_heads2": lambda j: qkv2.flip_heads(k, p, j),
132	            "links": last_links,
133	            "load_heads": lambda: self.load(loads2.head_loads(k, p, self.pool_core)),
134	            "load_biases": lambda: self.load(loads2.bias_loads(k, p, self.core)),
135	            "load_rows": lambda: self.load(loads2.row_loads(k, p)),
136	            "load_own": lambda: loads2.load_own_rows(k, p, self.one),
137	            "weigh2": lambda j: attention2.weigh(k, p, tile(j)),
138	            "flip_weights2": lambda j: attention2.flip_weights(k, p, tile(j)),
139	            "mix2": lambda j: attention2.mix_values(k, p, tile(j), attention2.owned(p, j)),
140	            "near_attend": lambda n: near_attention[n](),
141	            "near": lambda n: near_steps[n](),
142	            "own": lambda n: own_steps[n](),
143	            "own_lift": lambda f: own.lift(k, p, f),
144	            "own_lower": lambda s: own.lower(k, p, s),
145	        }
146	    def tinymoe(self):
147	        k, p = self.k, self.three
148	        sums, hidden = {}, {}
149	        def lift(x, *quarters):
150	            for quarter in quarters or range(4):
151	                experts3.lift(k, p, x, quarter, sums.setdefault(x, []))
152	        def gate(x):
153	            hidden[x] = experts3.gate(k, p, x, sums[x])
154	        pipeline = Pipeline(k.tc)
155	        def step(x):
156	            hidden[x] = pipeline.step(k, p, x, hidden[x - 1], self.sums)
157	        def lower(x):
158	            if x == 0:
159	                self.sums = experts3.output_banks(k)
160	            experts3.lower(k, p, x, hidden[x], self.sums)
161	        last_steps = (
162	            lambda: (output3.partial(k, p, self.sums), output3.scatter(self.link, p)),
163	            lambda: output3.finish(k, self.link, p),
164	            lambda: self.link.collect(
165	                [self.two.landed, p.landed],
166	                lambda: (own.store_output(k, self.two), output3.store(k, p)),
167	                ENGINE.SP,
168	                ENGINE.Activation,
169	            ),
170	        )
171	        return {
172	            "load_small": lambda: self.load(loads3.small_loads(k, p)),
173	            "load_lift": lambda x, *which: self.load(loads3.lift_loads(k, p, x, which or (0, 1))),
174	            "load_lower": lambda x: self.load(loads3.lower_loads(k, p, x)),
175	            "widen_gain": lambda: k.nc.scalar.copy(p.gain[:], p.gain_raw[:]),
176	            "flip3": lambda: tokens3.flip_tokens(k, p, self.two),
177	            "scales": lambda: tokens3.scales(k, p),
178	            "factors": lambda: tokens3.factors(k, p),
179	            "lift": lift,
180	            "gate": gate,
181	            "lower": lower,
182	            "expert": step,
183	            "finish": lambda n: last_steps[n](),
184	        }
185	def run(tc, ins, outs, stack):
186	    with tc.manual_schedule():
~~~

program.py lines 23 and 25 give scores 4, 5, 0, 1, then 4, 5 repeated, and lifts 2, 3, 4, 5, so lift(1, 0) holds bank 4 until gate(1) while weigh2(2) wants it. Who takes from the scores, own and lone pools in src?

~~~text
$ grep -rnE 'k\.(scores|own|lone|wide|pairs|near)\.take|banks\.take|lift_banks\(k|k\.(wide|pairs|near|own|lone|heads|turns),' src
src/tinymoe/experts.py:4:def lift_banks(k, count=2):
src/tinymoe/experts.py:13:        sums += lift_banks(k, 1)
src/tinymoe/pipeline.py:12:        banks, gated, lifted, hidden = lift_banks(k), plan.gated.take(), plan.lifted.take(), plan.hidden.take()
src/internlm/output.py:11:    bank = banks.take("share", [P, columns.stop - columns.start], F32)
src/longf/near.py:21:    return [k.near.take(name, [count, HALF], F32) for _ in range(2)]
src/longf/own.py:10:    out = k.lone.take("out2", [P, HALF], F32)
src/longf/own.py:19:    bank = k.lone.take("flip", [P, BLOCKS, P], BF16)
src/longf/own.py:34:    bank = k.own.take("hidden2", [P, TOKENS], F32)
src/longf/own.py:38:    bank = k.own.take("down2", [P, TOKENS], F32)
src/longf/own.py:53:    bank = k.lone.take("rows", [P, BLOCKS, P], F32)
src/longf/attention.py:23:    out = k.scores.take("score2", [group.count, width], F32)
~~~

Schedule lines 112-118 end the own steps and start mid-list, so own(0), which stands between lift(1, 1) and gate(1) in the score, is still unnamed. Which function does own(0) call, and does it take PSUM banks?

~~~text
$ cat -n src/schedule.py | sed -n '86,118p'
86	    def longf(self):
87	        k, p = self.k, self.two
88	        def last_links():
89	            arrivals = (p.mix_all, p.midT_all, *p.parts, self.three.parts, self.three.y_all)
90	            self.connect([*(t[:] for t in arrivals), self.one.far[:, :, :]], 8, "last")
91	        group = attention2.near_group()
92	        tile = attention2.tile_group
93	        near_steps = (
94	            lambda: near.begin_projection(k, p, self.one),
95	            lambda: near.end_projection(k, p),
96	            lambda: near.norm_mid(k, p),
97	            lambda: near.flip_mid(k, p),
98	            lambda: near.lift(k, p),
99	            lambda: near.begin_lower(k, p),
100	            lambda: near.lower(k, self.link, p),
101	            lambda: near.sum_parts(k, self.link, p),
102	        )
103	        near_attention = (
104	            lambda: attention2.score_heads(k, p, group),
105	            lambda: attention2.soften(k, p, group),
106	            lambda: attention2.flip_weights(k, p, group),
107	            lambda: (attention2.mix_values(k, p, group, p.near_mix[:]), attention2.gather_near(self.link, p)),
108	        )
109	        own_steps = (
110	            lambda: attention2.scatter_own(self.link, p),
111	            lambda: own.project(k, p),
112	            lambda: own.gather_mid(k, self.link, p),
113	            lambda: own.scatter_parts(self.link, p, 0),
114	            lambda: own.scatter_parts(self.link, p, 1),
115	            lambda: own.add(k, p),
116	            lambda: own.finish(k, p),
117	            lambda: own.send(self.link, p),
118	        )
~~~

The grep shows scores taken on one line of src, longf attention line 23, and schedule lines 109-110 make own(0) a scatter with no bank named. Thus the groups take 4, 5, then 0, 1, then 4, 5 thrice. Does the check pass once weigh2(2) and weigh2(3) take banks 0 and 1, which the flips share?

The message names score2_333 waiting for the bank of lift_332. In src/common/program.py, line 25 gives lifts banks 2, 3, 4, 5 in turn, and line 23 gives scores 4, 5, 0, 1, 4, 5, 4, 5, 4, 5, two per group. The takes of lift(0, 0), lift(0, 2) and lift(1, 0) make the third one bank 4. The change moved lift(1, 0) on line 94 of src/score.py ahead of weigh2(2) and weigh2(3), whose scores also take bank 4. Bank 4 keeps the lift sums until gate(1), on line 96, and lift(1, 1), lift(1, 2), lift(1, 3) and gate(1) stand behind weigh2(2), so a cycle closes. The far_sum(4) on line 94 also stands behind weigh2(2), so the waits of x2_own and mid2T_all on far_parts are likely consequences.

~~~diff
--- a/src/common/program.py
+++ b/src/common/program.py
@@ -20,7 +20,7 @@
         self.parts = Banks(self.arena, [4, 5])
         self.far = Banks(self.arena, [6, 7])
         self.near = Banks(self.arena, [2, 3])
-        self.scores = Banks(self.arena, [4, 5, 0, 1, 4, 5, 4, 5, 4, 5])
+        self.scores = Banks(self.arena, [4, 5, 0, 1, 4, 5, 0, 1, 0, 1])
         self.sums = Banks(self.arena, [6, 7])
         self.lifts = Banks(self.arena, [2, 3, 4, 5])
         self.lone = Banks(self.arena, [0])
~~~

The score of weigh2(2) and weigh2(3) then waits for earlier flips on banks 0 and 1, which precede it in the score, so the build likely schedules. The outputs likely agree with the reference and the check likely passes.

~~~text
tile_stack_internlm_longf_tinymoe.py: 40 modules, 1549 lines
Relative error of output 0 in the simulator: 4.048e-03
Relative error of output 1 in the simulator: 7.064e-03
Relative error of output 2 in the simulator: 8.037e-03
1 passed
~~~

The fix was run again with one part left out at a time (lines of the changed kernel):
- src/common/program.py:23: needed; without it: E   concourse.bass_interp.DeadlockException: Deadlock detected!
- src/score.py:92: needed; without it: E   concourse.bass_interp.DeadlockException: Deadlock detected!

## Why

Tile's scheduler stopped two builds, each on a cycle of waits. First, load_lift(2) on line 92 of src/score.py wrote gate[2] before flip2(3), whose copy into x2T on shared bytes waited for gate[2]'s readers, lift(2, 0) and lift(2, 1); these stood behind project2(3), which needs the copy. With the load moved, score2 of weigh2(2) waited for PSUM bank 4, held from lift(1, 0) until gate(1), which stood behind weigh2(2). Both patches together passed; either left out deadlocked.

The first try slipped in expecting no cycle once load_lift(2) moved: bank 4 still closed one.

In these runs load_lift(2) ahead of project2(3), or lift(1, 0) ahead of weigh2(2) on one bank, deadlocked; load_lift(2) behind project2(3), with weigh2(2) ahead of lift(1, 0) or on banks 0 and 1, passed.

Read before the verdict: src/tinymoe/plan.py:1-60, src/longf/plan.py:1-75, src/common/memory.py:1-40, src/common/arena.py:1-80, src/longf/tokens.py:1-40, src/schedule.py:1-58, docs/trainium-docs/programming-models/02-tile.md:46-68, src/common/stream.py:1-60, src/tinymoe/experts.py:1-30.
